# Will this change to a Trainium2 kernel pass its check?

The kernel runs 3 model parts in a row (loftr, wavlm, wan) on the 8 cores of one Trainium2 chip. It is written with Tile and Bass and kept as a source tree under src/, which a build step joins into one file. The check builds it, runs it in the instruction-level simulator with the race detector on, and compares the outputs with a reference. The source before the change passes.

## The change

~~~diff
--- a/src/common/lanes.py
+++ b/src/common/lanes.py
@@ -1,4 +1,5 @@
 from contextlib import contextmanager
+LN_EXP, GELU = "natural_log_exp_and_others", "gelu_apprx_tanh_and_others"
 class Lane:
     def __init__(self, tc, engine, name):
         self.e, self.sem, self.n, self.held = engine, tc.alloc_semaphore(name), 0, []
@@ -30,6 +31,8 @@
         if key not in self._me:
             self._me[key] = engine.partition_id()
         return self._me[key]
+    def table(self, name):
+        self.nc.scalar.preload_act_table_set(name)
     @contextmanager
     def section(self, name, extra=()):
         done = {}
--- a/src/loftr/front.py
+++ b/src/loftr/front.py
@@ -26,9 +26,9 @@
     s.small.up(nc.scalar.dma_start(out=t["l_bv"][0:1, :], in_=ins["loftr_b_v"].unsqueeze(0)), 16)
     s.small.holds(t["l_bias"], t["l_bv"], t["l_vrows"])
     s.rows.holds(t["l_vrows"])
-def later_loads(s, t, ins):
-    for name, src in (("wo", "w_o"), ("wup", "w_mup"), ("wdown", "w_mdown")):
-        s.halves(("l", name), t["l_" + name], ins["loftr_" + src])
+def later_loads(s, t, ins, names):
+    for name in names:
+        s.halves(("l", name), t["l_w" + name.lstrip("m")], ins["loftr_w_" + name])
 def tokens_in(h, s, k, t):
     nc, pe, dve = h.nc, h.pe, h.dve
     bank = h.bank[0]
--- a/src/loftr/layer.py
+++ b/src/loftr/layer.py
@@ -1,4 +1,5 @@
 from src.common import consts, vectors
+from src.common.lanes import GELU, LN_EXP
 from src.loftr import attend, close, front
 def _names(t, *names):
     return [t["l_" + n] for n in names]
@@ -8,6 +9,7 @@
         nc.gpsimd.memset(t["l_qbd"][:, :, :, :], 0.0)
         zeroed = h.pool.up(nc.gpsimd.memset(t["l_v1"][:, :, :], 1.0))
         front.loads(h, s, k, t, ins)
+        h.table(LN_EXP)
         h.dve.wait(*s.at["eye"])
         h.pe.wait(h.dve, consts.first(h, k))
         x = front.tokens_in(h, s, k, t)
@@ -40,6 +42,7 @@
         mixed = attend.mix(h, k, t, pa, pb)
         x1, x1b = close.project(h, k, t, mixed)
         have = close.second_norm(h, k, t, x1b)
+        h.table(GELU)
         y = close.feed_forward(h, k, t, have)
         h.pe.holds(*_names(t, "got", "sm", "v1", "qbd", "pa", "pb", "mix", "mixT", "x1b", "sq", "h", "hid", "wo", "wup", "wdown", "bias"), *h.bank)
         h.pe.holds(*(k[n] for n in ("ident", "ones", "pick80", "masked")))
--- a/src/schedule.py
+++ b/src/schedule.py
@@ -31,10 +31,11 @@
     y1_all = nc.dram_tensor("y1_all", [8, 64, 768], BF16)
     loftr.opening(h, s, k, l, ins)
     with s.block(h, "stream_loftr"):
-        loftr_front.later_loads(s, l, ins)
+        loftr_front.later_loads(s, l, ins, ("o", "mup"))
     wavlm.zeros(h, k, w)
     exchange.gather(tc, l["l_got"][:, :, :], l["l_send"][:, :])
-    with s.block(h, "stream_wavlm", small=s.late):
+    with s.block(h, "stream_wavlm", gate=l["l_got"], small=s.late):
+        loftr_front.later_loads(s, l, ins, ("mdown",))
         wavlm_loads.loads(s, w, ins)
         wavlm_loads.small_loads(h, s.late, nc.sync, k, w, ins)
         wan_loads.vector_rows(h, s.late, nc.sync, k["rows2"], ins)
@@ -47,44 +48,51 @@
     exchange.gather(tc, w["w_vg"][:, :, :], w["w_vs"][:, :])
     loftr.rows_out(h, k, l)
     with s.block(h, "stream_cross", gate=w["w_vg"], small=s.late):
-        wan_loads.late_small(h, s.late, nc.sync, n, ins)
-        wan_loads.cross_columns(s, n, ins)
         wavlm_loads.ffn_loads(s, w, ins)
         wan_loads.mod_columns(s, n, ins, 0)
+        wan_loads.mod_columns(s, n, ins, 1)
+        wan_loads.late_small(h, s.late, nc.sync, n, ins)
     wavlm.attention(h, s, k, w, l["l_y"], l["l_y"][:, :, 0:NA])
     exchange.gather(tc, flat(w["w_xg"]), flat3(w["w_nb"]))
-    wan.cross_sources(h, k, n)
-    with s.block(h, "stream_mod", gate=w["w_xg"]):
-        wan_loads.mod_columns(s, n, ins, 1)
+    wan.modulation(h, k, n)
+    exchange.gather(tc, n["n_modg"][:, :].rearrange("p (r c) -> p r c", r=8), n["n_msend"][:, :])
+    exchange.quiet_gather(tc, y0_all[:, :, :], l["l_ynat"][:, :], "R p f -> S R p f", w["w_xg"][:, :, :, :])
+    with s.block(h, "stream_slots", gate=w["w_xg"]):
         wan_loads.slot_columns(h, s, n, ins)
-    exchange.quiet_gather(tc, y0_all[:, :, :], l["l_ynat"][:, :], "R p f -> S R p f", w["w_xg"][:, :, :, :])
+        wan_loads.cross_columns(s, n, ins)
     wavlm.feed_forward(h, k, w)
     exchange.scatter(tc, flat(w["w_parts"]), flat(w["w_part"]))
-    exchange.gather(tc, n["n_kv2g"][:, :, :, :, :].rearrange("p t a r c -> p (t a) r c"), flat(n["n_kvs2"], "p t a c -> p (t a) c"), "R p j c -> S p j R c")
-    wan.modulation(h, k, n)
+    wan.spread(h, k, n)
+    wan.fold(h, n, range(0, 4))
+    wan.mem_columns(h, k, n)
     with s.block(h, "stream_o", gate=w["w_parts"]):
-        wan_loads.square(s, n, ins, "o", range(0, 3))
+        wan_loads.square(s, n, ins, "cq", range(0, 3))
     wavlm.finish(h, k, w)
     wan.input_norm(h, k, n, w)
-    exchange.gather(tc, n["n_modg"][:, :].rearrange("p (r c) -> p r c", r=8), n["n_msend"][:, :])
     exchange.gather(tc, flat(n["n_ng"]), flat3(n["n_wn"]))
-    wan.columns(h, k, n)
+    wan.fold(h, n, range(4, 6))
+    wan.cross_project(h, k, n)
     with s.block(h, "stream_cq", gate=n["n_ng"], small=s.late):
         wan_loads.rope_rows(h, s.late, nc.sync, n, ins)
-        wan_loads.square(s, n, ins, "o", range(3, 4))
-        wan_loads.square(s, n, ins, "cq", range(0, 3))
-    wan.rope_tables(h, k, n)
+        wan_loads.square(s, n, ins, "cq", range(3, 4))
+        wan_loads.square(s, n, ins, "o", range(0, 2))
     wan.queries_keys(h, k, n)
     exchange.gather(tc, n["n_sg"][:, :], n["n_srow"][:, :], "R p f -> S (R p) f")
-    wan.cross_keys(h, k, n)
+    exchange.quiet_gather(
+        tc, n["n_kv2g"][:, :, :, :, :].rearrange("p t a r c -> p (t a) r c"), flat(n["n_kvs2"], "p t a c -> p (t a) c"),
+        "R p j c -> S p j R c", n["n_sg"][:, :])
+    wan.rope_tables(h, k, n)
     wan.values_rope(h, k, n)
+    with s.block(h, "stream_co", gate=n["n_sg"]):
+        wan_loads.square(s, n, ins, "o", range(2, 4))
+        wan_loads.square(s, n, ins, "co", range(0, 2))
     wan.self_attention(h, k, n)
     exchange.scatter(tc, flat(n["n_recv"]), flat(n["n_send"]))
+    wan.cross_keys(h, k, n)
     wan.zeros(h, n)
     wavlm.rows_out(h, k, w)
-    with s.block(h, "stream_co", gate=n["n_recv"]):
-        wan_loads.square(s, n, ins, "cq", range(3, 4))
-        wan_loads.square(s, n, ins, "co", range(0, 4))
+    with s.block(h, "stream_ffn", gate=n["n_recv"]):
+        wan_loads.square(s, n, ins, "co", range(2, 4))
     wan.token_stages(h, k, n, w)
     with s.block(h, "stream_ffn"):
         wan_loads.feed_forward(s, n, ins)
--- a/src/wan/layer.py
+++ b/src/wan/layer.py
@@ -1,4 +1,5 @@
 from src.common import ffn
+from src.common.lanes import GELU, LN_EXP
 from src.wan import close, crosskv, mod, qkv, rope, selfatt, tokens
 from src.wan.config import B_UP, KA, KB, KT, QA, QB, UP_ROWS, UP_TILES
 def _names(t, *ns):
@@ -6,6 +7,7 @@
 def cond(h, k, t):
     with h.section("wan_cond"):
         mod.silu(h, k, t)
+        h.table(LN_EXP)
         h.act.holds(t["n_mods"], k["vecs2"])
         h.dve.holds(*_names(t, "sc", "mods"), k["vecs2"])
 def modulation(h, k, t):
@@ -13,24 +15,33 @@
         mod.columns(h, k, t, h.bank[7])
         h.pe.holds(*_names(t, "wmod", "sc"), h.bank[7])
         h.dve.holds(t["n_msend"], k["vecs2"], h.bank[7])
-def cross_sources(h, k, t):
+def mem_columns(h, k, t):
     with h.section("wan_mem"):
         crosskv.turn_mem(h, k, t, h.bank[0:3])
+        h.pe.holds(*_names(t, "mem", "memT"), k["ident"], *h.bank[0:3])
+        h.act.holds(t["n_memT"], h.bank[1])
+        h.dve.holds(t["n_memT"], h.bank[0], h.bank[2])
+def cross_project(h, k, t):
+    with h.section("wan_cross_project"):
         crosskv.project(h, k, t, h.bank[3:5])
-        h.pe.holds(*_names(t, "mem", "memT", "wckv", "bckv"), k["ident"], k["ones"], *h.bank[0:5])
-        h.act.holds(*_names(t, "memT", "kvs2"), *h.bank[0:5])
-        h.dve.holds(*_names(t, "memT", "kvs2"), *h.bank[0:5])
+        h.pe.holds(*_names(t, "memT", "wckv", "bckv"), k["ones"], *h.bank[3:5])
+        h.act.holds(t["n_kvs2"], h.bank[4])
+        h.dve.holds(t["n_kvs2"], h.bank[3])
 def cross_keys(h, k, t):
     with h.section("wan_keys"):
         crosskv.keys(h, k, t, h.bank[0:3])
         h.pe.holds(t["n_kv2g"], k["ident"], *h.bank[0:3])
         h.act.holds(*_names(t, "kv2g", "junk", "r2", "gg", "k2T"), *h.bank[0:3])
         h.dve.holds(*_names(t, "kv2g", "gg", "r2", "k2T"), k["vecs2"], *h.bank[0:3])
-def columns(h, k, t):
+def spread(h, k, t):
+    with h.section("wan_spread"):
+        mod.slot_bias(h, k, t, h.bank[5], mod.spread(h, t))
+        h.pe.holds(*_names(t, "raw", "mod0"), h.bank[5])
+        h.dve.holds(*_names(t, "mod0", "modg", "mods", "bslot"), k["vecs2"], h.bank[5])
+def fold(h, t, rows):
     with h.section("wan_fold"):
-        mod.fold(h, k, t, h.bank[3], mod.spread(h, t))
-        h.pe.holds(*_names(t, "raw", "mod0"), h.bank[3])
-        h.dve.holds(*_names(t, "raw", "mod0", "modg", "mods", "wf", "junk32", "bslot"), k["vecs2"], h.bank[3])
+        mod.fold(h, t, rows)
+        h.dve.holds(*_names(t, "raw", "mods", "wf", "junk32"))
 def rope_tables(h, k, t):
     with h.section("wan_tables"):
         rope.tables(h, k, t, h.bank[4:6])
@@ -75,6 +86,7 @@
         tokens.cross(h, k, t, q)
         x3b = tokens.cross_output(h, k, t)
         tokens.second_norm(h, k, t, x3b)
+        h.table(GELU)
         h.pe.holds(*_names(t, "recv", "mixB", "wo", "bias", "x2b", "wcq", "sq", "q2p", "k2T", "p2", "pT2", "kv2g", "cmix", "wco", "x3b"))
         h.pe.holds(k["pick64"], k["ones"], k["ident"], *h.bank)
         h.act.holds(*_names(t, "x2", "x2b", "sq", "rs", "p2", "neg", "tot", "pT2", "cmix", "x3", "x3b", "c"), *h.bank)
--- a/src/wan/mod.py
+++ b/src/wan/mod.py
@@ -26,7 +26,7 @@
     for at in (SCALE1, SCALE2):
         ins = nc.vector.tensor_scalar(m[:, at : at + 12], g[:, at : at + 12], 1.0, None, ALU.add)
     return dve.up(ins)
-def fold(h, k, t, bank, ready):
+def slot_bias(h, k, t, bank, ready):
     nc, pe, dve = h.nc, h.pe, h.dve
     pe.wait(dve, ready)
     for slot in range(6):
@@ -35,17 +35,16 @@
                 bank[:, slot : slot + 1], lhsT=t["n_raw"][:, kk, slot, :], rhs=t["n_mod0"][:, kk : kk + 1],
                 start=kk == 0, stop=kk == 11,
             )
-    done = pe.up(ins)
-    dve.wait(dve, ready)
+    dve.wait(pe, pe.up(ins))
+    return dve.up(nc.vector.tensor_tensor(t["n_bslot"][:, 0:6], bank[:, 0:6], k["vecs2"][:, B_SLOT : B_SLOT + 6], ALU.add))
+def fold(h, t, rows):
+    nc, dve = h.nc, h.dve
     tmp = t["n_junk32"]
-    for kk in range(6):
+    for kk in rows:
         top, low = (t["n_raw"][:, i, :, :].rearrange("p s c -> p (s c)") for i in (kk, 6 + kk))
         dve.then(nc.vector.tensor_scalar(tmp[:, :], low, t["n_mods"][:, SCALE1 + 6 + kk : SCALE1 + 7 + kk], None, ALU.mult))
-        ins = nc.vector.scalar_tensor_tensor(
+        dve.then(nc.vector.scalar_tensor_tensor(
             t["n_wf"][:, kk, :, :].rearrange("p s c -> p (s c)"), top, t["n_mods"][:, SCALE1 + kk : SCALE1 + kk + 1], tmp[:, :],
             ALU.mult, ALU.add,
-        )
-        dve.then(ins)
-    dve.wait(pe, done)
-    return dve.up(nc.vector.tensor_tensor(t["n_bslot"][:, 0:6], bank[:, 0:6], k["vecs2"][:, B_SLOT : B_SLOT + 6], ALU.add))
+        ))
 
--- a/src/wan/plan.py
+++ b/src/wan/plan.py
@@ -16,7 +16,7 @@
     ("n_memT", [128, 12, 256], BF16, "W1", 24576),
     ("n_junk", [128, 1536], BF16, "W2", 27648),
     ("n_junk32", [128, 768], F32, "W2", 30720),
-    ("n_kvs2", [128, 2, 2, 192], BF16, "W1", 64512),
+    ("n_kvs2", [128, 2, 2, 192], BF16, "AC", 23744),
     ("n_kv2g", [128, 2, 2, 8, 192], BF16, "AC", 0),
     ("n_k2T", [128, 12, 256], BF16, "AC", 12288),
     ("n_modg", [128, 72], F32, "CK", 15456),
--- a/src/wavlm/layer.py
+++ b/src/wavlm/layer.py
@@ -1,4 +1,5 @@
 from src.common import ffn, vectors
+from src.common.lanes import GELU, LN_EXP
 from src.wan.config import ROWS_USED
 from src.wavlm import attend, close, qkv
 from src.wavlm.config import B_UP, FF_TILES, KT
@@ -25,6 +26,7 @@
         used = [*h.bank[0:5], *h.bank[6:8]]
         attend.window_attention(h, s, k, t)
         close.project(h, k, t, view)
+        h.table(GELU)
         h.pe.holds(*_names(t, "kg", "qbd", "pos", "p", "vn", "pT", "mixT", "wo", "bias", "x1b", "sq"), *used)
         h.pe.holds(*(k[n] for n in ("ident", "flip", "pick64", "ones")))
         h.act.holds(*_names(t, "p", "pT", "neg", "sum", "mixT", "x1", "x1b", "c", "sq", "rs", "n", "nb"), *used)
@@ -33,6 +35,7 @@
     with h.section("wavlm_ffn"):
         bias = k["vecs2"][:, B_UP : B_UP + FF_TILES]
         have = ffn.up(h, x=t["w_xg"], w=t["w_wup"], bias=bias, hid=t["w_hid"], kt=KT, tiles=FF_TILES, rows=128, banks=h.bank[0:2])
+        h.table(LN_EXP)
         ffn.down(h, hid=t["w_hid"], w=t["w_wdown"], send=t["w_part"], tiles=FF_TILES, rows=128, nt=KT, banks=h.bank[2:8], have=have)
         h.pe.holds(*_names(t, "xg", "wup", "wdown", "hid"), *h.bank)
         h.act.holds(*_names(t, "hid", "part"), k["vecs2"], *h.bank)
~~~

## Review

The diff moves n_kvs2 in src/wan/plan.py from region W1 at 64512 to region AC at 23744, with its write and gather now later. Which tiles in src/ are placed in regions AC and W1, and at which offsets, so that the neighbours of the new place are known?

~~~text
$ grep -rnE '"(AC|W1|W2|CK)", [0-9]+|"(AC|W1|W2|CK)"' src
src/wan/plan.py:3:    ("n_wmod", [128, 12, 1152], BF16, "W1", 36864),
src/wan/plan.py:4:    ("n_wo", [128, 12, 1536], BF16, "W1", 0),
src/wan/plan.py:5:    ("n_wcq", [128, 12, 1536], BF16, "W1", 36864),
src/wan/plan.py:6:    ("n_wco", [128, 12, 1536], BF16, "W2", 0),
src/wan/plan.py:7:    ("n_wup", [128, 12, 560], BF16, "W1", 0),
src/wan/plan.py:8:    ("n_wdown", [112, 5, 1536], BF16, "W1", 13440),
src/wan/plan.py:9:    ("n_hg", [128, 8, 12, 64], BF16, "W1", 36864),
src/wan/plan.py:10:    ("n_part", [128, 8, 12, 64], BF16, "W1", 49152),
src/wan/plan.py:11:    ("n_parts", [128, 8, 12, 64], BF16, "W1", 61440),
src/wan/plan.py:15:    ("n_mem", [128, 2, 1536], BF16, "W1", 18432),
src/wan/plan.py:16:    ("n_memT", [128, 12, 256], BF16, "W1", 24576),
src/wan/plan.py:17:    ("n_junk", [128, 1536], BF16, "W2", 27648),
src/wan/plan.py:18:    ("n_junk32", [128, 768], F32, "W2", 30720),
src/wan/plan.py:19:    ("n_kvs2", [128, 2, 2, 192], BF16, "W1", 64512),
src/wan/plan.py:20:    ("n_kv2g", [128, 2, 2, 8, 192], BF16, "AC", 0),
src/wan/plan.py:21:    ("n_k2T", [128, 12, 256], BF16, "AC", 12288),
src/wan/plan.py:22:    ("n_modg", [128, 72], F32, "CK", 15456),
src/wan/plan.py:23:    ("n_mods", [128, 72], F32, "CK", 15744),
src/wan/plan.py:24:    ("n_sc", [128, 12], BF16, "CK", 16032),
src/wan/plan.py:25:    ("n_mod0", [128, 12], BF16, "CK", 16064),
src/wan/plan.py:26:    ("n_bslot", [128, 8], F32, "CK", 16096),
src/wan/plan.py:27:    ("n_msend", [128, 9], F32, "CK", 16160),
src/wan/plan.py:28:    ("n_gg", [128, 12], F32, "CK", 16224),
src/wan/plan.py:29:    ("n_r2", [128, 2], F32, "CK", 16288),
src/wan/plan.py:30:    ("n_bias", [12, 4, 128], BF16, "CK", 7264),
src/wan/plan.py:31:    ("n_bckv", [1, 384], BF16, "CK", 8544),
src/wan/plan.py:32:    ("n_wn", [128, 6, 64], BF16, "AC", 29888),
src/wan/plan.py:33:    ("n_ng", [128, 8, 6, 64], BF16, "W2", 18432),
src/wan/plan.py:34:    ("n_csn", [128, 12, 64], BF16, "AC", 35264),
src/wan/plan.py:35:    ("n_dup", [128, 12, 128], BF16, "W2", 24576),
src/wan/plan.py:46:    ("n_srow", [1, 1024], BF16, "AC", 25280),
src/wan/plan.py:47:    ("n_sg", [8, 1024], BF16, "AC", 31424),
src/wan/plan.py:48:    ("n_neg", [128, 6], F32, "AC", 23296),
src/wan/plan.py:49:    ("n_tot", [128, 6], F32, "AC", 23328),
src/wan/plan.py:50:    ("n_rq", [128, 6], F32, "AC", 23360),
src/wan/plan.py:51:    ("n_send", [128, 8, 2, 64], BF16, "AC", 18432),
src/wan/plan.py:52:    ("n_recv", [128, 8, 2, 64], BF16, "AC", 20480),
src/wan/plan.py:53:    ("n_mixB", [128, 4, 64], BF16, "AC", 22784),
src/wan/plan.py:54:    ("n_x2", [128, 12, 64], F32, "W2", 36864),
src/wan/plan.py:55:    ("n_x2b", [128, 12, 64], BF16, "W2", 39936),
(124 lines in all)
~~~

The result lists the first 40 of 124 placements: n_kvs2 at AC 23744 now faces n_srow at AC 25280 and n_rq at AC 23360, but the lines cut off between 35 and 80 may hold more. What are the other WAN tiles, and where do the missing lines 12 to 14 and 36 to 45 place n_raw, n_wckv and their kind?

~~~text
$ cat -n src/wan/plan.py | sed -n '1,80p'
1	from src.common.arena import BF16, F32
2	ROWS = [
3	    ("n_wmod", [128, 12, 1152], BF16, "W1", 36864),
4	    ("n_wo", [128, 12, 1536], BF16, "W1", 0),
5	    ("n_wcq", [128, 12, 1536], BF16, "W1", 36864),
6	    ("n_wco", [128, 12, 1536], BF16, "W2", 0),
7	    ("n_wup", [128, 12, 560], BF16, "W1", 0),
8	    ("n_wdown", [112, 5, 1536], BF16, "W1", 13440),
9	    ("n_hg", [128, 8, 12, 64], BF16, "W1", 36864),
10	    ("n_part", [128, 8, 12, 64], BF16, "W1", 49152),
11	    ("n_parts", [128, 8, 12, 64], BF16, "W1", 61440),
12	    ("n_raw", [128, 12, 6, 128], BF16, "WM", 0),
13	    ("n_wckv", [128, 12, 384], BF16, "WM", 18432),
14	    ("n_wf", [128, 6, 6, 128], BF16, "WF", 0),
15	    ("n_mem", [128, 2, 1536], BF16, "W1", 18432),
16	    ("n_memT", [128, 12, 256], BF16, "W1", 24576),
17	    ("n_junk", [128, 1536], BF16, "W2", 27648),
18	    ("n_junk32", [128, 768], F32, "W2", 30720),
19	    ("n_kvs2", [128, 2, 2, 192], BF16, "W1", 64512),
20	    ("n_kv2g", [128, 2, 2, 8, 192], BF16, "AC", 0),
21	    ("n_k2T", [128, 12, 256], BF16, "AC", 12288),
22	    ("n_modg", [128, 72], F32, "CK", 15456),
23	    ("n_mods", [128, 72], F32, "CK", 15744),
24	    ("n_sc", [128, 12], BF16, "CK", 16032),
25	    ("n_mod0", [128, 12], BF16, "CK", 16064),
26	    ("n_bslot", [128, 8], F32, "CK", 16096),
27	    ("n_msend", [128, 9], F32, "CK", 16160),
28	    ("n_gg", [128, 12], F32, "CK", 16224),
29	    ("n_r2", [128, 2], F32, "CK", 16288),
30	    ("n_bias", [12, 4, 128], BF16, "CK", 7264),
31	    ("n_bckv", [1, 384], BF16, "CK", 8544),
32	    ("n_wn", [128, 6, 64], BF16, "AC", 29888),
33	    ("n_ng", [128, 8, 6, 64], BF16, "W2", 18432),
34	    ("n_csn", [128, 12, 64], BF16, "AC", 35264),
35	    ("n_dup", [128, 12, 128], BF16, "W2", 24576),
36	    ("n_cs", [128, 2, 768], BF16, "WM", 24576),
37	    ("n_kq", [128, 1792], BF16, "WM", 0),
38	    ("n_rot", [128, 1792], BF16, "WM", 3584),
39	    ("n_sqr", [128, 2, 512], BF16, "WM", 7168),
40	    ("n_t1", [128, 512], BF16, "WM", 9216),
41	    ("n_t2", [128, 512], BF16, "WM", 10240),
42	    ("n_rk", [128, 512], F32, "WM", 11264),
43	    ("n_p", [128, 3, 512], BF16, "WM", 13312),
44	    ("n_v", [128, 4, 256], BF16, "WM", 16384),
45	    ("n_pT", [128, 4, 768], BF16, "WM", 18432),
46	    ("n_srow", [1, 1024], BF16, "AC", 25280),
47	    ("n_sg", [8, 1024], BF16, "AC", 31424),
48	    ("n_neg", [128, 6], F32, "AC", 23296),
49	    ("n_tot", [128, 6], F32, "AC", 23328),
50	    ("n_rq", [128, 6], F32, "AC", 23360),
51	    ("n_send", [128, 8, 2, 64], BF16, "AC", 18432),
52	    ("n_recv", [128, 8, 2, 64], BF16, "AC", 20480),
53	    ("n_mixB", [128, 4, 64], BF16, "AC", 22784),
54	    ("n_x2", [128, 12, 64], F32, "W2", 36864),
55	    ("n_x2b", [128, 12, 64], BF16, "W2", 39936),
56	    ("n_x3", [128, 12, 64], F32, "W2", 41472),
57	    ("n_x3b", [128, 12, 64], BF16, "W2", 44544),
58	    ("n_q2p", [128, 6, 4, 64], BF16, "WM", 0),
59	    ("n_p2", [128, 6, 256], BF16, "WM", 3072),
60	    ("n_pT2", [128, 12, 128], BF16, "WM", 6144),
61	    ("n_cmix", [128, 12, 64], BF16, "WM", 9216),
62	    ("n_c", [128, 12, 64], F32, "WM", 10752),
63	    ("n_sq", [128, 12, 64], BF16, "WM", 13824),
64	    ("n_n", [128, 12, 64], BF16, "WM", 15360),
65	    ("n_h3", [128, 12, 64], BF16, "WM", 16896),
66	    ("n_rs", [128, 64], F32, "AC", 22528),
67	    ("n_hid", [112, 5, 512], BF16, "WM", 18432),
68	    ("n_y", [128, 12, 64], BF16, "WM", 0),
69	    ("n_ynat", [128, 768], BF16, "WM", 3072),
70	    ("n_yall", [128, 8, 768], BF16, "AC", 0),
71	]
~~~

The placement list from src/wan/plan.py shows that tiles share regions at fixed offsets, and the diff reorders the stream blocks in src/schedule.py. What is the old order of sections and gathers up to line 80 of src/schedule.py?

~~~text
$ cat -n src/schedule.py | sed -n '1,80p'
1	from src.common import consts, exchange
2	from src.common.arena import Arena, BF16
3	from src.common.lanes import Hands, Lane
4	from src.common.stream import Stream
5	from src.loftr import front as loftr_front
6	from src.loftr import layer as loftr
7	from src.loftr import plan as loftr_plan
8	from src.loftr.config import NA, NB
9	from src.wan import layer as wan
10	from src.wan import loads as wan_loads
11	from src.wan import plan as wan_plan
12	from src.wavlm import layer as wavlm
13	from src.wavlm import plan as wavlm_plan
14	from src.wavlm import qkv as wavlm_loads
15	def flat(t, pattern="p a b c -> p a (b c)"):
16	    return t[:, :, :, :].rearrange(pattern)
17	def flat3(t):
18	    return t[:, :, :].rearrange("p a b -> p (a b)")
19	def run(tc, ins, outs):
20	    nc = tc.nc
21	    arena = Arena(nc)
22	    h = Hands(tc)
23	    s = Stream(tc)
24	    s.small, s.rows, s.late, s.v = (Lane(tc, None, n) for n in ("small", "rows", "late", "v"))
25	    k = arena.plan(consts.ROWS)
26	    l, w, n = arena.plan(loftr_plan.ROWS), arena.plan(wavlm_plan.ROWS), arena.plan(wan_plan.ROWS)
27	    ins = {name: v[:] for name, v in ins.items()}
28	    ins["table"] = nc.inline_tensor(consts.table_data(), name="table_in")[:, :]
29	    ins["percore"] = nc.inline_tensor(consts.per_core_data().reshape(8 * 128, consts.PER_CORE), name="percore_in")[:, :]
30	    y0_all = nc.dram_tensor("y0_all", [8, 80, 768], BF16)
31	    y1_all = nc.dram_tensor("y1_all", [8, 64, 768], BF16)
32	    loftr.opening(h, s, k, l, ins)
33	    with s.block(h, "stream_loftr"):
34	        loftr_front.later_loads(s, l, ins)
35	    wavlm.zeros(h, k, w)
36	    exchange.gather(tc, l["l_got"][:, :, :], l["l_send"][:, :])
37	    with s.block(h, "stream_wavlm", small=s.late):
38	        wavlm_loads.loads(s, w, ins)
39	        wavlm_loads.small_loads(h, s.late, nc.sync, k, w, ins)
40	        wan_loads.vector_rows(h, s.late, nc.sync, k["rows2"], ins)
41	    loftr.inside(h, k, l)
42	    loftr.closing(h, k, l)
43	    wavlm.vector_table(h, k, w)
44	    wan.cond(h, k, n)
45	    wavlm.project(h, s, k, w, l["l_y"], l["l_y"][:, :, 0:NA])
46	    exchange.gather(tc, flat(w["w_kg"]), flat3(w["w_ks"]))
47	    exchange.gather(tc, w["w_vg"][:, :, :], w["w_vs"][:, :])
48	    loftr.rows_out(h, k, l)
49	    with s.block(h, "stream_cross", gate=w["w_vg"], small=s.late):
50	        wan_loads.late_small(h, s.late, nc.sync, n, ins)
51	        wan_loads.cross_columns(s, n, ins)
52	        wavlm_loads.ffn_loads(s, w, ins)
53	        wan_loads.mod_columns(s, n, ins, 0)
54	    wavlm.attention(h, s, k, w, l["l_y"], l["l_y"][:, :, 0:NA])
55	    exchange.gather(tc, flat(w["w_xg"]), flat3(w["w_nb"]))
56	    wan.cross_sources(h, k, n)
57	    with s.block(h, "stream_mod", gate=w["w_xg"]):
58	        wan_loads.mod_columns(s, n, ins, 1)
59	        wan_loads.slot_columns(h, s, n, ins)
60	    exchange.quiet_gather(tc, y0_all[:, :, :], l["l_ynat"][:, :], "R p f -> S R p f", w["w_xg"][:, :, :, :])
61	    wavlm.feed_forward(h, k, w)
62	    exchange.scatter(tc, flat(w["w_parts"]), flat(w["w_part"]))
63	    exchange.gather(tc, n["n_kv2g"][:, :, :, :, :].rearrange("p t a r c -> p (t a) r c"), flat(n["n_kvs2"], "p t a c -> p (t a) c"), "R p j c -> S p j R c")
64	    wan.modulation(h, k, n)
65	    with s.block(h, "stream_o", gate=w["w_parts"]):
66	        wan_loads.square(s, n, ins, "o", range(0, 3))
67	    wavlm.finish(h, k, w)
68	    wan.input_norm(h, k, n, w)
69	    exchange.gather(tc, n["n_modg"][:, :].rearrange("p (r c) -> p r c", r=8), n["n_msend"][:, :])
70	    exchange.gather(tc, flat(n["n_ng"]), flat3(n["n_wn"]))
71	    wan.columns(h, k, n)
72	    with s.block(h, "stream_cq", gate=n["n_ng"], small=s.late):
73	        wan_loads.rope_rows(h, s.late, nc.sync, n, ins)
74	        wan_loads.square(s, n, ins, "o", range(3, 4))
75	        wan_loads.square(s, n, ins, "cq", range(0, 3))
76	    wan.rope_tables(h, k, n)
77	    wan.queries_keys(h, k, n)
78	    exchange.gather(tc, n["n_sg"][:, :], n["n_srow"][:, :], "R p f -> S (R p) f")
79	    wan.cross_keys(h, k, n)
80	    wan.values_rope(h, k, n)
~~~

src/wan/plan.py lines 15, 16 and 4 put n_mem, n_memT and n_wo in overlapping bytes of W1. The diff moves cross_columns, slot_columns and square between blocks: what does each load in src/wan/loads.py write?

~~~text
$ cat -n src/wan/loads.py | sed -n '1,80p'
1	from concourse import bass
2	from src.common.stream import weight_view
3	from src.wan.config import B_MOD, B_SLOT, B_UP, COND, G_CK, G_CQ, G_SLOT
4	def slots(me):
5	    return (me // 2) * 3 + (me % 2) * 2, (me // 2) * 3 + 1
6	def vector_rows(h, lane, engine, rows, ins):
7	    def up(dst, src):
8	        lane.up(engine.dma_start(out=dst, in_=src), 16)
9	    def lines(name):
10	        return ins["wan_" + name].rearrange("(n p) -> n p", p=128)
11	    up(rows[COND : COND + 12, :], ins["wan_cond"].rearrange("o (n p) -> (o n) p", p=128))
12	    up(rows[B_MOD : B_MOD + 9, :], lines("b_mod"))
13	    heads = slots(h.me(engine))
14	    for i, name in enumerate(("b_q", "b_k", "b_v")):
15	        for j in range(2):
16	            up(rows[B_SLOT + 2 * i + j : B_SLOT + 2 * i + j + 1, :], lines(name)[bass.ds(heads[j], 1), :])
17	    for i, name in enumerate(("g_qn", "g_kn")):
18	        for j in range(2):
19	            up(rows[G_SLOT + 2 * i + j : G_SLOT + 2 * i + j + 1, :], lines(name)[bass.ds(heads[j], 1), :])
20	    up(rows[G_CQ : G_CQ + 12, :], lines("g_cqn"))
21	    up(rows[G_CK : G_CK + 12, :], lines("g_ckn"))
22	    up(rows[B_UP : B_UP + 5, 0:112], ins["wan_b_up"].rearrange("(n p) -> n p", p=112))
23	def cross_columns(s, t, ins):
24	    s.halves(("n", "mem"), t["n_mem"], ins["wan_mem"], parts=1)
25	    for i, name in enumerate(("w_ck", "w_cv")):
26	        s.load(t["n_wckv"][:, :, i * 192 : i * 192 + 192], weight_view(ins["wan_" + name]), t["n_wckv"])
27	def mod_columns(s, t, ins, part):
28	    src = weight_view(ins["wan_w_mod"])
29	    rows = slice(6 * part, 6 * part + 6)
30	    s.load(t["n_wmod"][:, rows, :], src[:, rows, :], t["n_wmod"])
31	def slot_columns(h, s, t, ins):
32	    heads = slots(h.me(h.nc.sync))
33	    for i, name in enumerate(("w_q", "w_k", "w_v")):
34	        for j in range(2):
35	            src = weight_view(ins["wan_" + name])[:, :, bass.ds(heads[j] * 128, 128)]
36	            s.load(t["n_raw"][:, :, 2 * i + j, :], src, t["n_raw"])
37	def square(s, t, ins, name, parts):
38	    src = weight_view(ins["wan_w_" + name])
39	    for i in parts:
40	        rows = slice(3 * i, 3 * i + 3)
41	        s.load(t["n_w" + name][:, rows, :], src[:, rows, :], t["n_w" + name])
42	def feed_forward(s, t, ins):
43	    s.load(t["n_wup"][:, :, :], weight_view(ins["wan_w_up"]), t["n_wup"])
44	    s.load(t["n_wdown"][:, :, :], ins["wan_w_down"].rearrange("(k p) n -> p k n", p=112), t["n_wdown"])
45	def late_small(h, lane, engine, t, ins):
46	    for i, name in enumerate(("b_o", "b_cq", "b_co", "b_down")):
47	        lane.up(engine.dma_start(out=t["n_bias"][:, i, :], in_=ins["wan_" + name].rearrange("(n p) -> n p", p=128)), 16)
48	    for i, name in enumerate(("b_ck", "b_cv")):
49	        lane.up(engine.dma_start(out=t["n_bckv"][0:1, i * 192 : i * 192 + 192], in_=ins["wan_" + name].unsqueeze(0)), 16)
50	    lane.holds(t["n_bias"], t["n_bckv"])
51	def rope_rows(h, lane, engine, t, ins):
52	    half = h.me(engine) % 2
53	    for i, name in enumerate(("cos", "sin")):
54	        src = ins["wan_" + name].rearrange("(a p) d -> p a d", p=128)
55	        lane.up(engine.dma_start(out=t["n_csn"][:, i * 6 : i * 6 + 4, :], in_=src), 16)
56	        lane.up(engine.dma_start(out=t["n_csn"][:, i * 6 + 4 : i * 6 + 6, :], in_=src[:, bass.ds(half * 2, 2), :]), 16)
57	    lane.holds(t["n_csn"])
~~~

src/wan/loads.py lines 23 to 41 show cross_columns using both s.halves and s.load while mod_columns, slot_columns and square use s.load; which lane each raises was not shown. The moved blocks use gate; stream_wavlm, stream_cross and stream_cq also use small. How do block, load and halves in src/common/stream.py order a load against earlier users and later readers?

~~~text
$ cat -n src/common/stream.py | sed -n '1,60p'
1	from contextlib import contextmanager
2	from src.common.lanes import Lane
3	RING = 12
4	class Stream:
5	    def __init__(self, tc):
6	        self.tc = tc
7	        self.ring = [Lane(tc, tc.nc.sync, f"ring{i}") for i in range(RING)]
8	        self.turn = 0
9	        self.at = {}
10	    @contextmanager
11	    def block(self, h, name, gate=None, small=None):
12	        with h.section(name, [*self.ring, *([small] if small else [])]):
13	            if gate is not None:
14	                sp = self.tc.nc.sync
15	                h.sp.up(sp.keepalive_nop([sp.lower_ap(gate[:])]))
16	                h.sp.holds(gate)
17	            yield
18	    def load(self, dst, src, holds, engine=None):
19	        lane = self.ring[self.turn % RING]
20	        self.turn += 1
21	        engine = engine or self.tc.nc.sync
22	        if lane.n:
23	            engine.wait_ge(lane.sem, lane.n)
24	        lane.up(engine.dma_start(out=dst, in_=src), 16)
25	        lane.holds(holds, at=lane.n)
26	        return lane, lane.n
27	    def halves(self, key, dst, w, parts=2):
28	        src = weight_view(w)
29	        kt = src.shape[1]
30	        for i in range(parts):
31	            rows = slice(i * kt // parts, (i + 1) * kt // parts)
32	            self.at[(*key, i)] = self.load(dst[:, rows, :], src[:, rows, :], dst)
33	def weight_view(w):
34	    return w.rearrange("(k p) n -> p k n", p=128)
~~~

src/common/stream.py lines 11 to 26 show a block as a section of ring lanes, opened, where a gate is given, by a no-op on sync reading it; a load waits for its ring lane, one of 12, if that lane has already counted in the block. Ordering against other tiles rests on h.section and holds, which the diff also shows. What does src/common/lanes.py make of held tiles?

~~~text
$ cat -n src/common/lanes.py | sed -n '1,72p'
1	from contextlib import contextmanager
2	class Lane:
3	    def __init__(self, tc, engine, name):
4	        self.e, self.sem, self.n, self.held = engine, tc.alloc_semaphore(name), 0, []
5	    def up(self, ins, by=1):
6	        ins.then_inc(self.sem, by)
7	        self.n += by
8	        return self.n
9	    def then(self, ins):
10	        self.wait(self, self.up(ins))
11	        return self.n
12	    def wait(self, lane, count):
13	        if count:
14	            self.e.wait_ge(lane.sem, count)
15	    def holds(self, *tensors, at=None):
16	        self.held.append((at, [t[:] for t in tensors]))
17	class Hands:
18	    def __init__(self, tc):
19	        self.tc, self.nc = tc, tc.nc
20	        nc = tc.nc
21	        self.pe, self.act, self.dve, self.pool = (
22	            Lane(tc, e, n) for e, n in ((nc.tensor, "pe"), (nc.scalar, "act"), (nc.vector, "dve"), (nc.gpsimd, "pool"))
23	        )
24	        self.sp = Lane(tc, nc.sync, "sp")
25	        self.lanes = [self.pe, self.act, self.dve, self.pool, self.sp]
26	        self._me = {}
27	        self.bank = [nc.alloc_psum_tensor(f"bank{i}", [128, 512]) for i in range(8)]
28	    def me(self, engine):
29	        key = str(engine.engine)
30	        if key not in self._me:
31	            self._me[key] = engine.partition_id()
32	        return self._me[key]
33	    @contextmanager
34	    def section(self, name, extra=()):
35	        done = {}
36	        lanes = [*self.lanes, *extra]
37	        for lane in lanes:
38	            lane.n, lane.held = 0, []
39	        with self.tc.tile_critical(name=name, done=done):
40	            yield
41	            for lane in lanes:
42	                assert lane.n or not lane.held, f"{name}: {lane.sem} holds tensors but never counts"
43	                if lane.n:
44	                    done[(lane.sem, lane.n)] = []
45	                for at, tensors in lane.held:
46	                    done.setdefault((lane.sem, at or lane.n), []).extend(tensors)
~~~

src/common/lanes.py lines 33 to 46 show sections with zeroed counts, handing a done map of semaphore counts to tile_critical. Hazards: W1 50688 on (wmod part 1, now in stream_cross), AC 23744 (n_kvs2), W2 30720 (n_junk32), WM and the gathers. Which WavLM and LoFTR tiles lie there?

~~~text
$ grep -rnE '^    \("[lw]_[a-zA-Z0-9]+", .*"(AC|W1|W2|WM|WF)"' src
src/wavlm/plan.py:3:    ("w_wk", [128, 6, 768], BF16, "W2", 0),
src/wavlm/plan.py:4:    ("w_wv", [128, 6, 768], BF16, "W2", 9216),
src/wavlm/plan.py:5:    ("w_wq", [128, 6, 768], BF16, "W2", 18432),
src/wavlm/plan.py:6:    ("w_wo", [128, 6, 768], BF16, "W2", 27648),
src/wavlm/plan.py:7:    ("w_wup", [128, 6, 384], BF16, "W2", 36864),
src/wavlm/plan.py:8:    ("w_wdown", [128, 3, 768], BF16, "W2", 41472),
src/wavlm/plan.py:13:    ("w_pos", [128, 6, 256], BF16, "WF", 0),
src/wavlm/plan.py:14:    ("w_qbd", [128, 6, 2, 64], BF16, "WF", 3072),
src/wavlm/plan.py:15:    ("w_vn", [128, 2, 768], BF16, "WF", 4608),
src/wavlm/plan.py:16:    ("w_vg", [64, 8, 768], BF16, "AC", 0),
src/wavlm/plan.py:17:    ("w_kg", [128, 8, 6, 64], BF16, "AC", 12288),
src/wavlm/plan.py:18:    ("w_ks", [128, 6, 64], BF16, "AC", 18432),
src/wavlm/plan.py:19:    ("w_neg", [128, 6], F32, "AC", 19200),
src/wavlm/plan.py:20:    ("w_sum", [128, 6], F32, "AC", 19232),
src/wavlm/plan.py:21:    ("w_x1", [128, 6, 64], F32, "AC", 19456),
src/wavlm/plan.py:22:    ("w_x1b", [128, 6, 64], BF16, "AC", 20992),
src/wavlm/plan.py:23:    ("w_rs", [128, 64], F32, "AC", 21760),
src/wavlm/plan.py:24:    ("w_sq", [128, 6, 64], BF16, "AC", 22016),
src/wavlm/plan.py:25:    ("w_p", [128, 6, 256], BF16, "AC", 25280),
src/wavlm/plan.py:26:    ("w_pT", [128, 12, 128], BF16, "AC", 28352),
src/wavlm/plan.py:27:    ("w_c", [128, 6, 64], F32, "AC", 31424),
src/wavlm/plan.py:28:    ("w_n", [128, 6, 64], F32, "AC", 32960),
src/wavlm/plan.py:29:    ("w_nb", [128, 6, 64], BF16, "AC", 34496),
src/wavlm/plan.py:30:    ("w_hid", [128, 3, 512], BF16, "AC", 35264),
src/wavlm/plan.py:31:    ("w_xg", [128, 8, 6, 64], BF16, "W2", 0),
src/wavlm/plan.py:32:    ("w_part", [128, 8, 6, 64], BF16, "W2", 6144),
src/wavlm/plan.py:33:    ("w_parts", [128, 8, 6, 64], BF16, "W2", 12288),
src/wavlm/plan.py:34:    ("w_x2", [128, 6, 64], F32, "AC", 25280),
src/wavlm/plan.py:35:    ("w_x2b", [128, 6, 64], BF16, "AC", 26816),
src/wavlm/plan.py:36:    ("w_y", [128, 6, 64], BF16, "AC", 27584),
src/wavlm/plan.py:37:    ("w_ynat", [64, 768], BF16, "AC", 28352),
src/loftr/plan.py:3:    ("l_wk", [128, 6, 768], BF16, "W1", 0),
src/loftr/plan.py:4:    ("l_wv", [128, 6, 768], BF16, "W1", 9216),
src/loftr/plan.py:5:    ("l_wq", [128, 6, 768], BF16, "W1", 18432),
src/loftr/plan.py:6:    ("l_wo", [128, 6, 768], BF16, "W1", 27648),
src/loftr/plan.py:7:    ("l_wup", [128, 6, 1536], BF16, "W1", 36864),
src/loftr/plan.py:8:    ("l_wdown", [128, 12, 768], BF16, "W1", 55296),
src/loftr/plan.py:12:    ("l_xrow", [80, 768], BF16, "AC", 1856),
src/loftr/plan.py:13:    ("l_xT", [128, 6, 80], BF16, "AC", 3392),
src/loftr/plan.py:14:    ("l_c", [128, 6, 80], F32, "AC", 4352),
(62 lines in all)
~~~

The result shows w_sq ending at AC 22784 and w_p starting at 25280, with the LoFTR rows in AC cut off after src/loftr/plan.py line 14; n_kvs2 fills exactly 23744 to 25280. Which LoFTR tiles lie in AC and WM, and which others in AC near 23744 or in CK near n_modg at 15456?

~~~text
$ grep -rnE '\("l_[a-zA-Z0-9]+", .*"(AC|WM|WF)"|\("([^n]|n[^_])[^"]*", .*("CK"|"WM")|\("w_[a-zA-Z0-9]+", .*"AC", 2[2-5]' src
src/wavlm/plan.py:9:    ("w_bias", [6, 5, 128], BF16, "CK", 10336),
src/wavlm/plan.py:10:    ("w_bv", [1, 768], BF16, "CK", 11616),
src/wavlm/plan.py:11:    ("w_mixT", [128, 6, 64], BF16, "CK", 13152),
src/wavlm/plan.py:12:    ("w_vs", [64, 768], BF16, "CK", 13920),
src/wavlm/plan.py:24:    ("w_sq", [128, 6, 64], BF16, "AC", 22016),
src/wavlm/plan.py:25:    ("w_p", [128, 6, 256], BF16, "AC", 25280),
src/wavlm/plan.py:34:    ("w_x2", [128, 6, 64], F32, "AC", 25280),
src/common/consts.py:9:    ("ident", [128, 128], BF16, "CK", 0),
src/common/consts.py:10:    ("flip", [128, 128], BF16, "CK", 256),
src/common/consts.py:11:    ("swap", [128, 128], BF16, "CK", 512),
src/common/consts.py:12:    ("ones", [128, 128], BF16, "CK", 768),
src/common/consts.py:13:    ("causal", [80, 80], BF16, "CK", 1024),
src/common/consts.py:14:    ("pick80", [12, 12, 80], BF16, "CK", 1184),
src/common/consts.py:15:    ("pick64", [12, 12, 64], BF16, "CK", 3104),
src/common/consts.py:16:    ("masked", [128, 8, 128], BF16, "CK", 4640),
src/common/consts.py:17:    ("percore", [128, PER_CORE], F32, "CK", 6688),
src/common/consts.py:18:    ("cols", [128, 4], BF16, "CK", 16128),
src/common/consts.py:19:    ("vecs", [128, 24], F32, "CK", 6752),
src/common/consts.py:20:    ("vecs2", [128, 104], F32, "CK", 6848),
src/loftr/plan.py:9:    ("l_bias", [12, 5, 128], BF16, "CK", 7264),
src/loftr/plan.py:10:    ("l_bv", [1, 768], BF16, "CK", 8544),
src/loftr/plan.py:11:    ("l_vrows", [128, 128], BF16, "CK", 10080),
src/loftr/plan.py:12:    ("l_xrow", [80, 768], BF16, "AC", 1856),
src/loftr/plan.py:13:    ("l_xT", [128, 6, 80], BF16, "AC", 3392),
src/loftr/plan.py:14:    ("l_c", [128, 6, 80], F32, "AC", 4352),
src/loftr/plan.py:15:    ("l_sq", [128, 6, 80], BF16, "AC", 6272),
src/loftr/plan.py:16:    ("l_rs", [128, 80], F32, "AC", 7232),
src/loftr/plan.py:17:    ("l_n", [128, 6, 80], BF16, "AC", 7552),
src/loftr/plan.py:18:    ("l_h", [128, 6, 80], BF16, "AC", 8512),
src/loftr/plan.py:19:    ("l_kT", [128, 6, 80], BF16, "AC", 9472),
src/loftr/plan.py:20:    ("l_e1", [128, 480], F32, "AC", 10432),
src/loftr/plan.py:21:    ("l_e2", [128, 480], F32, "AC", 12352),
src/loftr/plan.py:22:    ("l_qbd", [128, 6, 2, 80], BF16, "AC", 14272),
src/loftr/plan.py:23:    ("l_v1", [80, 12, 65], BF16, "AC", 16192),
src/loftr/plan.py:24:    ("l_knat", [80, 768], BF16, "AC", 17760),
src/loftr/plan.py:25:    ("l_send", [128, 780], BF16, "AC", 19296),
src/loftr/plan.py:26:    ("l_got", [128, 8, 780], BF16, "AC", 20864),
src/loftr/plan.py:27:    ("l_sm", [80, 12, 80], BF16, "AC", 33344),
src/loftr/plan.py:28:    ("l_pa", [128, 390], BF16, "AC", 35264),
src/loftr/plan.py:29:    ("l_pb", [128, 390], BF16, "AC", 36064),
(47 lines in all)
~~~

The result leaves CK 15456 on to WAN tiles and consts cols and shows l_got over AC 20864 to 33344, but cuts off after 40 of 47 rows, so l_y and l_ynat stay unplaced; l_ynat may share n_kvs2's bytes. How do gather and quiet_gather in src/common/exchange.py order the destination and the extra tensor argument?

~~~text
$ cat -n src/common/exchange.py | sed -n '1,60p'
1	ALL = [list(range(8))]
2	def _send(tc, dst, src, **how):
3	    with tc.collective(replica_groups=ALL, shared_outs=[dst], sems=1) as cc:
4	        (got,) = cc.sems
5	        inc = cc.remote_dma_broadcast_einops(dst, src, remote_sem=got, **how)
6	        cc.wait_inc(got, inc, acquire=[dst])
7	def quiet_gather(tc, dst, src, pattern, after):
8	    pool = tc.nc.gpsimd
9	    gate = pool.keepalive_nop([pool.lower_ap(after)])
10	    with tc.issue_after(gate.ins):
11	        gather(tc, dst, src, pattern)
12	def gather(tc, dst, src, pattern="R p f -> S p R f"):
13	    _send(tc, dst, src, repeat=pattern)
14	def scatter(tc, dst, src, pattern="R p S f -> S p R f"):
15	    _send(tc, dst, src, rearrange=pattern)
~~~

src/common/exchange.py lines 2 to 11 show each transfer as a collective acquiring its destination on arrival, with quiet_gather first placing a no-op on gpsimd that reads the gate; how a source is released was not shown. The split of wan_mem narrows holds per bank: in src/wan/crosskv.py, which engine touches which bank, and does project use counts taken in turn_mem?

~~~text
$ cat -n src/wan/crosskv.py | sed -n '1,75p'
1	import math
2	from concourse import mybir
3	from src.common import norms
4	from src.wan.config import D, EPS, G_CK, G_CQ
5	ALU, ACT = mybir.AluOpType, mybir.ActivationFunctionType
6	BF16 = mybir.dt.bfloat16
7	def turn_mem(h, k, t, banks):
8	    nc, pe, act, dve = h.nc, h.pe, h.act, h.dve
9	    for b, bank in enumerate(banks):
10	        view = bank[:, :].bitcast(BF16)
11	        for i in range(4):
12	            for tt in range(2):
13	                at = i * 256 + tt * 128
14	                src = t["n_mem"][:, tt, (b * 4 + i) * 128 : (b * 4 + i) * 128 + 128]
15	                ins = nc.tensor.transpose(view[:, at : at + 128], src, k["ident"][:, :])
16	        turned = pe.up(ins)
17	        lane, copy = (act, nc.scalar.copy) if b % 2 else (dve, nc.vector.tensor_copy)
18	        lane.wait(pe, turned)
19	        have = lane.up(copy(t["n_memT"][:, b * 4 : b * 4 + 4, :], view.rearrange("p (k r) -> p k r", r=256)))
20	        pe.wait(lane, have)
21	def project(h, k, t, banks):
22	    nc, pe, act, dve = h.nc, h.pe, h.act, h.dve
23	    for tt, bank in enumerate(banks):
24	        out = bank[:, 0:384]
25	        nc.tensor.matmul(out, lhsT=k["ones"][0:1, :], rhs=t["n_bckv"][0:1, :], start=True, stop=False)
26	        for kk in range(12):
27	            ins = nc.tensor.matmul(out, lhsT=t["n_memT"][:, kk, tt * 128 : tt * 128 + 128], rhs=t["n_wckv"][:, kk, :], start=False, stop=kk == 11)
28	        done = pe.up(ins)
29	        lane, copy = (act, nc.scalar.copy) if tt else (dve, nc.vector.tensor_copy)
30	        lane.wait(pe, done)
31	        lane.up(copy(t["n_kvs2"][:, tt, :, :], out.rearrange("p (a c) -> p a c", a=2)))
32	def keys(h, k, t, banks):
33	    nc, pe, act, dve = h.nc, h.pe, h.act, h.dve
34	    vecs = k["vecs2"]
35	    dve.up(nc.vector.tensor_tensor(t["n_gg"][:, :], vecs[:, G_CQ : G_CQ + 12], vecs[:, G_CK : G_CK + 12], ALU.mult))
36	    gains = dve.n
37	    for tt in range(2):
38	        src = t["n_kv2g"][:, tt, 0, :, :].rearrange("p r c -> p (r c)")
39	        act.then(nc.scalar.activation(t["n_junk"][:, :], src, ACT.Square, accum_out=t["n_r2"][:, tt : tt + 1]))
40	    scale = norms.rsqrt(h, t["n_r2"][:, :], t["n_r2"][:, :], 1.0 / D, EPS)
41	    dve.wait(act, scale)
42	    for tt in range(2):
43	        src = t["n_kv2g"][:, tt, 0, :, :].rearrange("p r c -> p (r c)")
44	        ins = nc.vector.tensor_scalar(src, src, t["n_r2"][:, tt : tt + 1], None, ALU.mult)
45	    pe.wait(dve, dve.up(ins))
46	    act.wait(dve, gains)
47	    free = {}
48	    for b in range(3):
49	        bank = banks[b]
50	        view = bank[:, :].bitcast(BF16)
51	        for i in range(4):
52	            head = b * 4 + i
53	            for tt in range(2):
54	                src = t["n_kv2g"][:, tt, 0, :, :].rearrange("p r c -> p (r c)")[:, head * 128 : head * 128 + 128]
55	                ins = nc.tensor.transpose(view[:, i * 256 + tt * 128 : i * 256 + tt * 128 + 128], src, k["ident"][:, :])
56	        turned = pe.up(ins)
57	        lane = act if b % 2 else dve
58	        lane.wait(pe, turned)
59	        for i in range(4):
60	            head = b * 4 + i
61	            out, src, g = t["n_k2T"][:, head, :], view[:, i * 256 : i * 256 + 256], t["n_gg"][:, head : head + 1]
62	            if lane is act:
63	                ins = nc.scalar.activation(out, src, ACT.Copy, scale=g)
64	            else:
65	                ins = nc.vector.tensor_scalar(out, src, g, None, ALU.mult)
66	        lane.up(ins)
~~~

src/wan/crosskv.py lines 9 to 31 show banks 0 and 2 copied by DVE and 1 by ACT, project's first bank by DVE and second by ACT, matching the split holds, and project taking no count from turn_mem. Source release stays unread. Who reads l_ynat or l_y, and when?

~~~text
$ grep -rnE 'l_y|"ynat"|y0_all|"l_x1|"l_mix|"l_hid|exchange\.|def rows_out|n_kvs2|"kvs2"' src
src/wan/layer.py:21:        h.act.holds(*_names(t, "memT", "kvs2"), *h.bank[0:5])
src/wan/layer.py:22:        h.dve.holds(*_names(t, "memT", "kvs2"), *h.bank[0:5])
src/wan/layer.py:94:        h.act.holds(*_names(t, "x2", "y", "ynat"), *h.bank[0:3])
src/wan/crosskv.py:31:        lane.up(copy(t["n_kvs2"][:, tt, :, :], out.rearrange("p (a c) -> p a c", a=2)))
src/wan/plan.py:19:    ("n_kvs2", [128, 2, 2, 192], BF16, "W1", 64512),
src/wavlm/layer.py:47:def rows_out(h, k, t):
src/schedule.py:30:    y0_all = nc.dram_tensor("y0_all", [8, 80, 768], BF16)
src/schedule.py:36:    exchange.gather(tc, l["l_got"][:, :, :], l["l_send"][:, :])
src/schedule.py:45:    wavlm.project(h, s, k, w, l["l_y"], l["l_y"][:, :, 0:NA])
src/schedule.py:46:    exchange.gather(tc, flat(w["w_kg"]), flat3(w["w_ks"]))
src/schedule.py:47:    exchange.gather(tc, w["w_vg"][:, :, :], w["w_vs"][:, :])
src/schedule.py:54:    wavlm.attention(h, s, k, w, l["l_y"], l["l_y"][:, :, 0:NA])
src/schedule.py:55:    exchange.gather(tc, flat(w["w_xg"]), flat3(w["w_nb"]))
src/schedule.py:60:    exchange.quiet_gather(tc, y0_all[:, :, :], l["l_ynat"][:, :], "R p f -> S R p f", w["w_xg"][:, :, :, :])
src/schedule.py:62:    exchange.scatter(tc, flat(w["w_parts"]), flat(w["w_part"]))
src/schedule.py:63:    exchange.gather(tc, n["n_kv2g"][:, :, :, :, :].rearrange("p t a r c -> p (t a) r c"), flat(n["n_kvs2"], "p t a c -> p (t a) c"), "R p j c -> S p j R c")
src/schedule.py:69:    exchange.gather(tc, n["n_modg"][:, :].rearrange("p (r c) -> p r c", r=8), n["n_msend"][:, :])
src/schedule.py:70:    exchange.gather(tc, flat(n["n_ng"]), flat3(n["n_wn"]))
src/schedule.py:78:    exchange.gather(tc, n["n_sg"][:, :], n["n_srow"][:, :], "R p f -> S (R p) f")
src/schedule.py:82:    exchange.scatter(tc, flat(n["n_recv"]), flat(n["n_send"]))
src/schedule.py:91:    exchange.gather(tc, flat(n["n_hg"]), flat3(n["n_h3"]))
src/schedule.py:92:    exchange.quiet_gather(tc, y1_all[:, :, :], w["w_ynat"][:, :], "R p f -> S R p f", n["n_hg"][:, :, :, :])
src/schedule.py:94:    exchange.scatter(tc, flat(n["n_parts"]), flat(n["n_part"]))
src/schedule.py:96:    nc.scalar.dma_start(out=y0[0:512, :].rearrange("(r p) f -> r p f", p=NA), in_=y0_all[:, 0:NA, :])
src/schedule.py:97:    nc.scalar.dma_start(out=y0[512:640, :].rearrange("(r p) f -> r p f", p=NB), in_=y0_all[:, NA:, :])
src/schedule.py:100:    exchange.gather(tc, n["n_yall"][:, :, :], n["n_ynat"][:, :])
src/loftr/layer.py:48:def rows_out(h, k, t):
src/loftr/layer.py:51:        h.pe.holds(t["l_y"], k["ident"], h.bank[1])
src/loftr/layer.py:52:        h.act.holds(t["l_ynat"], h.bank[1])
src/loftr/close.py:10:    done = pe.up(matmul.weight_cols(nc, h.bank[5], t["l_wo"], t["l_mixT"], KT, 6, N))
src/loftr/close.py:12:    x1 = dve.up(nc.vector.tensor_tensor(t["l_x1"][:, :, :], h.bank[5][:, 0:480].rearrange("p (k n) -> p k n", n=N), t["l_xT"][:, :, :], ALU.add))
src/loftr/close.py:14:    return x1, act.up(nc.scalar.copy(t["l_x1b"][:, :, :], t["l_x1"][:, :, :]))
src/loftr/close.py:17:        h, x=t["l_x1"][:, :, :], xb=t["l_x1b"], ready=lambda: h.pe.wait(h.act, x1b), ones=k["ones"][:, :],
src/loftr/close.py:31:            t["l_hid"][:, part * 6 : part * 6 + 6, :], bank[:, 0:480].rearrange("p (k n) -> p k n", n=N), ACT.Gelu_apprx_tanh))
src/loftr/close.py:34:    done = pe.up(matmul.weight_cols(nc, h.bank[0], t["l_wdown"], t["l_hid"], 12, 6, N))
src/loftr/close.py:37:        t["l_y"][:, :, :], h.bank[0][:, 0:480].rearrange("p (k n) -> p k n", n=N), t["l_x1"][:, :, :], ALU.add))
src/loftr/close.py:42:        ins = nc.tensor.transpose(view[:, i * 128 : (i + 1) * 128], t["l_y"][:, i, :], k["ident"][:, :])
src/loftr/close.py:44:    return act.up(nc.scalar.copy(t["l_ynat"][:, :], view))
src/loftr/plan.py:30:    ("l_x1", [128, 6, 80], F32, "AC", 36864),
src/loftr/plan.py:31:    ("l_mix", [80, 768], BF16, "AC", 10432),
(48 lines in all)
~~~

The result places l_x1 and l_mix but cuts l_y and l_ynat; l_ynat is written in rows_out (src/schedule.py line 48) and read by the gather at line 60, which the new order puts before cross_project. Still open: repeated section names stream_ffn and wan_fold, preloaded table names and source release. Which lines in lib/concourse define preload_act_table_set and tile_critical?

~~~text
$ grep -rnE 'def (tile_critical|issue_after|preload_act_table_set|keepalive_nop|collective|remote_dma_broadcast_einops)|preload_act_table_set|natural_log_exp_and_others|gelu_apprx_tanh_and_others|local_sem|(duplicate|[Uu]nique).*(name|critical)|critical.*preload' lib/concourse
(library or docs, not printed)
~~~

That grep printed tile_critical in lib/concourse/tile_rust.pyi line 849, but no definition of preload_act_table_set or rule on repeated names. Those stay open. The byte, bank and order hazards read in src/ come out safe. Does the check on the changed kernel pass?

## Verdict

1. The change moves modulation and the n_modg gather earlier, splits wan_mem and the fold, reorders weight loads, delays the n_kv2g gather and moves n_kvs2 to AC 23744.
2. Weights: src/wan/loads.py 37-41 loads three rows of 3072 bytes per part. Parts 0 and 1 of n_wo end at 18432, where n_mem starts (plan.py 15). Parts 2 and 3 cover n_mem and n_memT, but stream_co follows cross_project. n_wcq covers n_wmod after modulation. The later n_wco parts cover n_junk (27648) after cross_keys.
3. n_kvs2 takes 2*2*192*2 = 1536 bytes and ends at 25280, where n_srow starts; n_rq ends at 23384. Of earlier users, l_got is read long before. The l_ynat row was not printed; its write in rows_out and its gather come before cross_project in the new order.
4. Split holds: crosskv.py 9-31 gives DVE banks 0, 2, 3 and ACT banks 1, 4, as the new holds say; project takes no turn_mem count, so zeroed lanes do no harm.
5. Queues: each gate of stream.py 11-17 names a tile whose gather or scatter stands earlier in program order; n_kv2g follows n_sg on gpsimd (exchange.py 7-11). No cycle was found.
6. Open: source release in collectives, repeated section names stream_ffn and wan_fold, and the preloaded tables were not read. The weightiest risk is source release for a tile at n_kvs2's bytes; it likely holds.

Forecast: passes.

## The check

~~~text
tile_stack_loftr_wavlm_wan.py: 36 modules, 1764 lines
Relative error of output 0 in the simulator: 3.018e-03
Relative error of output 1 in the simulator: 8.437e-03
Relative error of output 2 in the simulator: 8.072e-03
1 passed
~~~

## What the pass rests on

The changed kernel passed, with relative errors of 3.018e-03, 8.437e-03 and 8.072e-03, which answers the verdict's question. The diff moves n_kvs2 off W1 64512, where part 3 of n_wcq begins (36864 plus 9 rows of 3072 bytes). In the changed src/schedule.py, does that load stand between cross_project and the gather of n_kvs2?

~~~text
$ cat -n src/schedule.py | sed -n '54,100p'
54	        wan_loads.late_small(h, s.late, nc.sync, n, ins)
55	    wavlm.attention(h, s, k, w, l["l_y"], l["l_y"][:, :, 0:NA])
56	    exchange.gather(tc, flat(w["w_xg"]), flat3(w["w_nb"]))
57	    wan.modulation(h, k, n)
58	    exchange.gather(tc, n["n_modg"][:, :].rearrange("p (r c) -> p r c", r=8), n["n_msend"][:, :])
59	    exchange.quiet_gather(tc, y0_all[:, :, :], l["l_ynat"][:, :], "R p f -> S R p f", w["w_xg"][:, :, :, :])
60	    with s.block(h, "stream_slots", gate=w["w_xg"]):
61	        wan_loads.slot_columns(h, s, n, ins)
62	        wan_loads.cross_columns(s, n, ins)
63	    wavlm.feed_forward(h, k, w)
64	    exchange.scatter(tc, flat(w["w_parts"]), flat(w["w_part"]))
65	    wan.spread(h, k, n)
66	    wan.fold(h, n, range(0, 4))
67	    wan.mem_columns(h, k, n)
68	    with s.block(h, "stream_o", gate=w["w_parts"]):
69	        wan_loads.square(s, n, ins, "cq", range(0, 3))
70	    wavlm.finish(h, k, w)
71	    wan.input_norm(h, k, n, w)
72	    exchange.gather(tc, flat(n["n_ng"]), flat3(n["n_wn"]))
73	    wan.fold(h, n, range(4, 6))
74	    wan.cross_project(h, k, n)
75	    with s.block(h, "stream_cq", gate=n["n_ng"], small=s.late):
76	        wan_loads.rope_rows(h, s.late, nc.sync, n, ins)
77	        wan_loads.square(s, n, ins, "cq", range(3, 4))
78	        wan_loads.square(s, n, ins, "o", range(0, 2))
79	    wan.queries_keys(h, k, n)
80	    exchange.gather(tc, n["n_sg"][:, :], n["n_srow"][:, :], "R p f -> S (R p) f")
81	    exchange.quiet_gather(
82	        tc, n["n_kv2g"][:, :, :, :, :].rearrange("p t a r c -> p (t a) r c"), flat(n["n_kvs2"], "p t a c -> p (t a) c"),
83	        "R p j c -> S p j R c", n["n_sg"][:, :])
84	    wan.rope_tables(h, k, n)
85	    wan.values_rope(h, k, n)
86	    with s.block(h, "stream_co", gate=n["n_sg"]):
87	        wan_loads.square(s, n, ins, "o", range(2, 4))
88	        wan_loads.square(s, n, ins, "co", range(0, 2))
89	    wan.self_attention(h, k, n)
90	    exchange.scatter(tc, flat(n["n_recv"]), flat(n["n_send"]))
91	    wan.cross_keys(h, k, n)
92	    wan.zeros(h, n)
93	    wavlm.rows_out(h, k, w)
94	    with s.block(h, "stream_ffn", gate=n["n_recv"]):
95	        wan_loads.square(s, n, ins, "co", range(2, 4))
96	    wan.token_stages(h, k, n, w)
97	    with s.block(h, "stream_ffn"):
98	        wan_loads.feed_forward(s, n, ins)
99	    exchange.gather(tc, flat(n["n_hg"]), flat3(n["n_h3"]))
100	    exchange.quiet_gather(tc, y1_all[:, :, :], w["w_ynat"][:, :], "R p f -> S R p f", n["n_hg"][:, :, :, :])
~~~

src/schedule.py gives the order around n_kvs2; the placement itself comes from src/wan/plan.py. The diff gives AC 23744 for n_kvs2, while the l_ynat row stayed cut off before. What does the changed plan hold for n_kvs2, n_wcq and the LoFTR tiles l_y and l_ynat?

~~~text
$ grep -rnE '\("(n_kvs2|n_wcq|l_y|l_ynat)", ' src
src/wan/plan.py:5:    ("n_wcq", [128, 12, 1536], BF16, "W1", 36864),
src/wan/plan.py:19:    ("n_kvs2", [128, 2, 2, 192], BF16, "AC", 23744),
src/loftr/plan.py:35:    ("l_y", [128, 6, 80], BF16, "AC", 22784),
src/loftr/plan.py:36:    ("l_ynat", [80, 768], BF16, "AC", 23744),
~~~

The lines answer both questions: src/schedule.py line 77 loads part 3 of n_wcq between cross_project at line 74 and the gather of n_kvs2 at lines 81 to 83, and n_kvs2 and l_ynat both start at AC 23744. With n_kvs2 back at its old W1 64512, does the gather still read its own bytes?

The choice of AC 23744 for n_kvs2 keeps its 1536 bytes from cross_project (src/schedule.py line 74) until the gather of lines 81 to 83. At the old W1 64512 the load at line 77 of n_wcq rows 9 to 11, starting at 36864 + 9*3072 = 64512, falls between that write and that read in program order. Tile then likely orders the load after the copies into n_kvs2, and the gather after the load, so the send should read weights.

~~~diff
--- a/src/wan/plan.py
+++ b/src/wan/plan.py
@@ -16,7 +16,7 @@
     ("n_memT", [128, 12, 256], BF16, "W1", 24576),
     ("n_junk", [128, 1536], BF16, "W2", 27648),
     ("n_junk32", [128, 768], F32, "W2", 30720),
-    ("n_kvs2", [128, 2, 2, 192], BF16, "AC", 23744),
+    ("n_kvs2", [128, 2, 2, 192], BF16, "W1", 64512),
     ("n_kv2g", [128, 2, 2, 8, 192], BF16, "AC", 0),
     ("n_k2T", [128, 12, 256], BF16, "AC", 12288),
     ("n_modg", [128, 72], F32, "CK", 15456),
~~~

The build likely succeeds; the simulator likely stops at the gather of n_kvs2 with a "potentially conflicting with" message, a bad read of bytes last written through n_wcq. No deadlock or race report is expected.

~~~text
tile_stack_loftr_wavlm_wan.py: 36 modules, 1764 lines
E   concourse.bass_interp.WorkerFailure: Worker process crashed during simulation: 4 (exit code 1), 6 (exit code 1)
E   Worker 4 raised RuntimeError: Attempt to read data for sbuf tensor timed_kernel/n_kvs2_194 (id: 107) accessed memory that's potentially conflicting with
E     - timed_kernel/n_wcq_180 (debug: Some(OpDebugInfo(OpDebugInfoData { op_name: None, tensorizer_id: None, filename: Some("tile_stack_loftr_wavlm_wan.py"), lineno: Some(25), bass_funcname: Some("common_arena__Arena.place"), kernel_name: Some("test_tile_stack_loftr_wavlm_wan:timed_kernel"), 
E    [len(self.mem_ids) = 158]
E   caused by RuntimeError: in instruction I-1821: OpDebugInfo(OpDebugInfoData { op_name: None, tensorizer_id: None, filename: Some("tile_stack_loftr_wavlm_wan.py"), lineno: Some(192), bass_funcname: Some("common_exchange___send"), kernel_name: Some("test_tile_stack_loftr_wavlm_wan:timed_kernel"), 
E   (The other workers' errors are in this exception's `raised`, and on stderr.)
1 failed
~~~

## Why

The changed src/schedule.py writes n_kvs2 in cross_project (line 74), loads part 3 of n_wcq (line 77) and gathers n_kvs2 afterwards (lines 81 to 83). That part starts at W1 36864 + 9*3072 = 64512, the old place of n_kvs2; src/wan/plan.py line 19 now puts the tile at AC 23744. There it reuses the offsets of l_ynat, whose gather to y0_all is at line 59, ahead of cross_project. Putting only that placement back made the run fail in _send: a read of n_kvs2 met bytes potentially conflicting with n_wcq. The runs do not isolate the other parts of the change, such as the split holds or the new gates. In these runs the check passed where no load over n_kvs2's bytes stood between its write and its gather in program order, and failed where one did.

Read before the verdict: src/wan/plan.py:1-80, src/schedule.py:1-80, src/wan/loads.py:1-80, src/common/stream.py:1-60, src/common/lanes.py:1-72, src/common/exchange.py:1-60, src/wan/crosskv.py:1-75.
